# Will this change to a Trainium2 kernel pass its check?

The kernel runs 4 model parts in a row (aimv2, gmlpb, mamba370, rnnt) on the 8 cores of one Trainium2 chip. It is written with Tile and Bass and kept as a source tree under src/, which a build step joins into one file. The check builds it, runs it in the instruction-level simulator with the race detector on, and compares the outputs with a reference. The source before the change passes.

## The change

~~~diff
--- a/src/aimv2/attend.py
+++ b/src/aimv2/attend.py
@@ -54,9 +54,9 @@
             last = nc.tensor.transpose(ps[:, 128 * t:128 * t + 128], k["mixn"][:, t, :], k["ident"][:])
         self.mix_free = k.pe(last)
         k.pe.hold(nc.vector, self.mix_free)
-        for blk, lo, cols, core, cores, off, w in CLASSES:
+        for blk, lo, cols, name, core, cores, off, w in CLASSES:
             if blk == b:
-                out, cells = k["send1"][:, core:core + cores, off:off + w], ps[:, lo:lo + cols]
+                out, cells = k[name][:, core:core + cores, off:off + w], ps[:, lo:lo + cols]
                 if w == A:
                     out, cells = out.rearrange("p c (i j) -> p c i j", i=STEPS), cells.rearrange("p (i c j) -> p c i j", i=STEPS, c=CORES)
                 else:
--- a/src/aimv2/attention.py
+++ b/src/aimv2/attention.py
@@ -42,9 +42,9 @@
             feed.take(PIECES[i])
         norm.run(between)
         own = own_rows(k, k.io[XT + 4])
-        k.pool.hold(nc.sync, k.pool(nc.gpsimd.memset(k["h0"][:], 0.0)))
+        nc.gpsimd.memset(k["h0"][:], 0.0)
         rows = vectors.load(k, k.io[XT + 5])
-        k.stream.issue("gu5")
+        k.stream.issue("up4")
         feed.add(project(k, 0, 2, norm, k.bank[2], scaled[0]), project(k, 1, 2, norm, k.bank[3], scaled[1]))
         feed.drain()
         k.act.hold(nc.tensor)
@@ -58,7 +58,7 @@
         k.act.hold(nc.tensor)
         k.pe.hold(nc.gpsimd)
         permute(k)
-        k.stream.issue("down01")
+        k.stream.issue("down00")
         attend.weights(0, 0)
         for b in range(3):
             for g in range(3):
@@ -67,11 +67,12 @@
                 elif b < 2:
                     attend.weights(b + 1, 0)
                 if g == 0 and b:
-                    attend.place(b - 1)
+                    placed = attend.place(b - 1)
                 attend.products(b, g, lambda r: scores.step(1 + r % 2, b + 1))
             attend.normalize(b)
         end = attend.place(2)
-        finished(k, "send1", (k.dve, end))
+        finished(k, "send1a", (k.dve, placed))
+        finished(k, "send1b", (k.dve, end))
         finished(k, list(vectors.PLAN), (k.io[XT + 5], rows))
         finished(k, ["xo_0", "xo_1", "gm_0", "gm_1"], (k.io[XT + 4], own))
 
--- a/src/aimv2/config.py
+++ b/src/aimv2/config.py
@@ -6,7 +6,8 @@
 BLOCKS = [(0, 512), (512, 512), (1024, 256)]
 VTILES = [(0, 4), (4, 4), (8, 2)]
 GROUPS = [(0, 4), (4, 4), (8, 2)]
-CLASSES = [(0, 0, 480, 0, 8, 0, A), (0, 480, 32, 0, 8, A, B), (1, 0, 256, 0, 8, AB, C), (1, 256, 256, 0, 4, ABC, D), (2, 0, 256, 4, 4, ABC, D)]
+CLASSES = [(0, 0, 480, "send1a", 0, 8, 0, A), (0, 480, 32, "send1a", 0, 8, A, B), (1, 0, 256, "send1a", 0, 8, AB, C),
+           (1, 256, 256, "send1b", 0, 4, 0, D), (2, 0, 256, "send1b", 4, 4, 0, D)]
 GROUP_TOKENS = [(0, ABC), (ABC, D)]
 HID_GROUPS = [(0, 3), (3, 3), (6, 3), (9, 3), (12, 3), (15, 3), (18, 3), (21, 1)]
 
--- a/src/aimv2/dense.py
+++ b/src/aimv2/dense.py
@@ -2,25 +2,36 @@
 from src.aimv2.gate_up import gate_up
 from src.aimv2.project import norm, project
 from src.common.dims import ACT, GELU, LN_EXP, SILU
+from src.common.feed import warm
 from src.common.section import finished, section
 from src.gmlpb import dense_in
 from src.gmlpb.loads import constants
+from src.gmlpb.position import Turn
 from src.mamba370 import weights
-ISSUE = {1: "win0", 2: "down11", 3: "wout0", 5: "wzv", 6: "mwo00", 7: "mwo01"}
+ISSUE = {1: "win2", 2: "down10", 3: "down12", 5: "wout1", 6: "wpg", 7: "mwo00"}
 def dense(k):
     nc = k.nc
     with section(k, "aimv2_dense"):
         rows = constants(k, k.io[0])
         ready = k.act(nc.scalar.activation(k["hf"][:, 1:2], k["hdt"][:, 1:2], ACT.Exp))
         added, c = project(k)
-        k.stream.issue("win1")
+        k.stream.issue("down02")
+        turn = Turn(k)
+        turn.tiles(k.bank[4:6])
         ready = norm(k, added, c)
         nc.scalar.preload_act_table_set(SILU)
+        for _ in range(2):
+            copied = turn.copy(nc.scalar, k.act)
         ready = gate_up(k, ready, lambda g: k.stream.issue(ISSUE[g]) if g in ISSUE else None)
         nc.scalar.preload_act_table_set(LN_EXP)
+        copied[0].hold(nc.tensor, copied[1])
         ready = down_first(k, 0, k.bank[4], ready)
+        turn.tiles([k.bank[5], k.bank[7]])
+        warm(k, k.bank[3], 6)
         ready = dense_in.norm_in(k, ready, [k.bank[6]])
         nc.scalar.preload_act_table_set(GELU)
+        for _ in range(2):
+            copied = turn.copy(nc.scalar, k.act)
         k.io[0].hold(nc.tensor, rows)
         k.io[0].hold(nc.vector, rows)
         done = dense_in.second_half(k, ready, k.bank[0:3])
@@ -29,11 +40,17 @@
         ready = dense_in.rstd_second(k, c)
         send = dense_in.scale_second(k, ready)
         finished(k, "gvn", (k.dve, send))
-        finished(k, ["bank0", "bank1", "bank2"], (k.act, done[2]), (k.pe, k.pe.n))
         nc.scalar.preload_act_table_set(GELU)
         banks = [k.bank[b] for b in (3, 6, 7, 5)]
+        copied[0].hold(nc.tensor, copied[1])
         counts = dense_in.first_half(k, banks)
+        k.act.hold(nc.tensor, done[2])
+        turn.tiles(k.bank[0:3] + [k.bank[4]])
         dense_in.gelu_first(k, counts, banks)
-        weights.fold(k)
-        down_first(k, 1, k.bank[4])
+        for _ in range(4):
+            turned = turn.copy(nc.vector, k.dve)
+        finished(k, "wposT", turned, (k.act, copied[1]))
+        finished(k, ["bank0", "bank1", "bank2"], turned, (k.pe, k.pe.n))
+        weights.halves(k)
+        weights.fold(k, 0)
 
--- a/src/aimv2/loads.py
+++ b/src/aimv2/loads.py
@@ -19,14 +19,14 @@
     lane.dma(k.nc.sync.dma_start(out=k["wqkv"][:, :, i, :], in_=k.ins[f"aimv2_w_{'qkv'[i]}"].rearrange("(k p) n -> p k n", p=128)))
 def own_rows(k, lane):
     nc, x, g = k.nc, k.ins["aimv2_x"], k.ins["aimv2_g_m"]
-    pid = nc.sync.partition_id()
+    pid = nc.gpsimd.partition_id()
     abc, d = k["xo_0"], k["xo_1"]
-    lane.dma(nc.sync.dma_start(out=abc[0:A, :], in_=x[0:480, :].rearrange("(i r) f -> i r f", i=10)[:, bass.ds(pid * 6, 6), :]))
+    lane.dma(nc.gpsimd.dma_start(out=abc[0:A, :], in_=x[0:480, :].rearrange("(i r) f -> i r f", i=10)[:, bass.ds(pid * 6, 6), :]))
     for out, lo, hi, n in ((abc[A:AB, :], 480, 512, B), (abc[AB:ABC, :], 512, 768, C)):
-        lane.dma(nc.sync.dma_start(out=out, in_=x[lo:hi, :][bass.ds(pid * n, n), :]))
+        lane.dma(nc.gpsimd.dma_start(out=out, in_=x[lo:hi, :][bass.ds(pid * n, n), :]))
     for n in range(2):
-        lane.dma(nc.sync.dma_start(out=d[D * n:D * n + D, :], in_=x[768:1280, 512 * n:512 * n + 512][bass.ds(pid * D, D), :]))
-        lane.dma(nc.sync.dma_start(out=k["gm_1"][D * n:D * n + D, :], in_=g[512 * n:512 * n + 512].partition_broadcast(D)))
-    lane.dma(nc.sync.dma_start(out=k["gm_0"][:], in_=g.partition_broadcast(ABC)))
+        lane.dma(nc.gpsimd.dma_start(out=d[D * n:D * n + D, :], in_=x[768:1280, 512 * n:512 * n + 512][bass.ds(pid * D, D), :]))
+        lane.dma(nc.gpsimd.dma_start(out=k["gm_1"][D * n:D * n + D, :], in_=g[512 * n:512 * n + 512].partition_broadcast(D)))
+    lane.dma(nc.gpsimd.dma_start(out=k["gm_0"][:], in_=g.partition_broadcast(ABC)))
     return lane.n
 
--- a/src/aimv2/plan.py
+++ b/src/aimv2/plan.py
@@ -1,7 +1,7 @@
 from src.aimv2.config import DIM, T
 from src.common.arena import RECV
 from src.common.arena import WORK as W
-from src.common.dims import ABC, BF16, F32, OWN
+from src.common.dims import ABC, BF16, D, F32, OWN
 XT, XN, PT = 5, 4, 8
 PLAN = {
     "hT": (W, [128, 8, T], BF16),
@@ -21,11 +21,13 @@
     "nmb0": (W + 48128, [128, 512], BF16),
     "nmb1": (W + 49152, [128, 512], BF16),
     "mixn": (W + 50176, [128, 4, 128], BF16),
-    "send1": (W + 51200, [128, 8, OWN], BF16),
+    "send1a": (W + 51200, [128, 8, ABC], BF16),
+    "send1b": (W + 52736, [128, 8, D], BF16),
     "mx": (W + 53760, [128, 10, 4], F32),
     "nm": (W + 53920, [128, 10], F32),
     "rinv": (W + 53984, [128, 12], F32),
-    "recv1": (RECV, [128, 8, OWN], BF16),
+    "recv1a": (RECV, [128, 8, ABC], BF16),
+    "recv1b": (RECV + 1536, [128, 8, D], BF16),
     "x1_0": (W, [ABC, DIM], F32),
     "x1_1": (W + 4096, [128, 512], F32),
     "h2_0": (W + 6144, [ABC, DIM], BF16),
--- a/src/aimv2/project.py
+++ b/src/aimv2/project.py
@@ -2,19 +2,19 @@
 from src.common.flips import flip, flip_out
 from src.common.norms import rstd
 def project(k):
-    nc, pe, dve, recv = k.nc, k.pe, k.dve, k["recv1"]
+    nc, pe, dve = k.nc, k.pe, k.dve
     x0, x1 = k["x1_0"], k["x1_1"]
     out = []
     for n in range(2):
         for h in range(8):
             k.stream.ready(nc.tensor, f"wo{h // 4}")
-            last = nc.tensor.matmul(k.bank[n][0:ABC, :], recv[:, h, 0:ABC], k[f"wo{h // 4}"][:, h % 4, 512 * n:512 * n + 512], start=h == 0, stop=h == 7)
+            last = nc.tensor.matmul(k.bank[n][0:ABC, :], k["recv1a"][:, h, :], k[f"wo{h // 4}"][:, h % 4, 512 * n:512 * n + 512], start=h == 0, stop=h == 7)
         pe.hold(nc.vector, pe(last))
         cols = slice(512 * n, 512 * n + 512)
         out.append(dve(nc.vector.tensor_tensor(x0[:, cols], k.bank[n][0:ABC, :], k["xo_0"][:, cols], ALU.add)))
     for h in range(8):
         for n in range(2):
-            last = nc.tensor.matmul(k.bank[2][D * n:D * n + D, :], recv[:, h, ABC:ABC + D], k[f"wo{h // 4}"][:, h % 4, 512 * n:512 * n + 512], start=h == 0, stop=h == 7)
+            last = nc.tensor.matmul(k.bank[2][D * n:D * n + D, :], k["recv1b"][:, h, :], k[f"wo{h // 4}"][:, h % 4, 512 * n:512 * n + 512], start=h == 0, stop=h == 7)
     c = pe(last)
     for j in range(2):
         k.stream.release(f"wo{j}", pe, c)
--- a/src/common/arena.py
+++ b/src/common/arena.py
@@ -7,7 +7,8 @@
 WORK = 22 * KB
 RING = 86 * KB
 SLOT = 8 * KB
-SLOTS = 15
+SLOTS = 14
+EXTRA = RING + SLOT * SLOTS
 class Arena:
     def __init__(self, nc):
         self.nc = nc
--- a/src/common/exchange.py
+++ b/src/common/exchange.py
@@ -1,6 +1,9 @@
-def send(kit, out, src, pattern, rearrange=False):
-    with kit.tc.collective(replica_groups=[list(range(8))], shared_outs=[out], sems=1) as cc:
-        how = {"rearrange": pattern} if rearrange else {"repeat": pattern}
-        inc = cc.remote_dma_broadcast_einops(out, src, remote_sem=cc.sems[0], **how)
-        cc.wait_inc(cc.sems[0], inc, acquire=[out])
+def send(k, *moves):
+    with k.tc.collective(replica_groups=[list(range(8))], shared_outs=[m[0] for m in moves], sems=len(moves)) as cc:
+        counts = []
+        for sem, (out, src, pattern) in zip(cc.sems, moves):
+            how = "rearrange" if "S" in pattern.split("->")[0] else "repeat"
+            counts.append(cc.remote_dma_broadcast_einops(out, src, remote_sem=sem, **{how: pattern}))
+        for sem, count, (out, _, _) in zip(cc.sems, counts, moves):
+            cc.wait_inc(sem, count, acquire=[out])
 
--- a/src/common/outputs.py
+++ b/src/common/outputs.py
@@ -1,13 +1,12 @@
 from src.common import exchange
-from src.common.dims import A, AB, ABC, BF16, CORES, D, STEPS, rows_a
-def gather(k, name, src, shape):
-    g = k.nc.dram_tensor(name, [CORES, *shape], BF16)
-    exchange.send(k, g[:], src, "R p f -> S R p f")
-    return g
-def store(k, out, g, width, rows):
+from src.common.dims import A, AB, ABC, BF16, CORES, D, SEQ
+def gather(k, *sources):
+    out = [k.nc.dram_tensor(name, [CORES, *t.shape], BF16) for name, t in sources]
+    exchange.send(k, *[(g[:], t, "R p f -> S R p f") for g, (_, t) in zip(out, sources)])
+    return out
+def store(k, out, g, rows):
     start = k.nc.sync.dma_start
-    for c in range(CORES):
-        start(out=rows_a(out, width)[c], in_=g[c, 0:A, :].rearrange("(i j) f -> i j f", i=STEPS))
+    start(out=out[0:480, :].rearrange("(i c j) f -> c i (j f)", c=CORES, j=SEQ), in_=g[:, 0:A, :].rearrange("c (i j) f -> c i (j f)", j=SEQ))
     if rows >= AB:
         start(out=out[480:512, :].rearrange("(c r) f -> c r f", c=8), in_=g[:, A:AB, :])
     if rows >= ABC:
--- a/src/common/vectors.py
+++ b/src/common/vectors.py
@@ -18,7 +18,7 @@
     return k["cols"][:, FIRST[name]:FIRST[name] + n]
 def load(k, lane):
     nc, ins, rows = k.nc, k.ins, k["rows"]
-    start, pid = nc.sync.dma_start, nc.sync.partition_id()
+    start, pid = nc.gpsimd.dma_start, nc.gpsimd.partition_id()
     for name, lo in FIRST.items():
         if name != "taps":
             src = ins[name].rearrange("(k p) -> k p", p=128)
--- a/src/gmlpb/dense_out.py
+++ b/src/gmlpb/dense_out.py
@@ -1,6 +1,8 @@
+from src.aimv2.down import down_rest
 from src.common.dims import ABC, ALU
 from src.common.section import finished, section
 from src.mamba370.own import norm_in
+from src.mamba370.weights import tap_diagonals
 def dense_out(k):
     nc, pe, dve = k.nc, k.pe, k.dve
     with section(k, "gmlpb_out"):
@@ -16,9 +18,10 @@
         c = pe(nc.tensor.matmul(k.bank[5][0:ABC, :], k["ones"][row, 0:ABC], k["brow"][row, 0:512], start=False, stop=True))
         for h in range(2):
             k.stream.release(f"wout{h}", pe, c)
-        k.stream.issue("rdn1")
         pe.hold(nc.vector, c)
         c = dve(nc.vector.tensor_tensor(y[:], k.bank[5][0:ABC, :], k["y0_0"][:, 0:512], ALU.add))
         finished(k, "y1", (dve, c))
         finished(k, "send4", (dve, norm_in(k, c, k.bank[6])))
+        down_rest(k, k.bank[4])
+        tap_diagonals(k)
 
--- a/src/gmlpb/plan.py
+++ b/src/gmlpb/plan.py
@@ -1,9 +1,10 @@
-from src.common.arena import RECV
+from src.common.arena import EXTRA, RECV
 from src.common.arena import WORK as W
 from src.common.dims import ABC, BF16, CORES, F32
 from src.gmlpb.config import DIM, HALF, T
+WPP = [W + 12352, W + 13888, W + 16640, W + 18176, *(EXTRA + 1536 * i for i in range(4))]
 PLAN = {
-    **{f"wpp{i}": (W + 1536 * i, [ABC, CORES, ABC], BF16) for i in range(8)},
+    **{f"wpp{i}": (WPP[i], [ABC, CORES, ABC], BF16) for i in range(8)},
     "y1": (W + 15552, [ABC, DIM], BF16),
     "wposT": (W + 20480, [ABC, CORES, T], BF16),
     "gs": (W + 41728, [ABC, HALF], BF16),
--- a/src/gmlpb/position.py
+++ b/src/gmlpb/position.py
@@ -1,5 +1,4 @@
 from src.common.dims import A, AB, ABC, BF16
-from src.common.lanes import Ring
 def permute(k):
     g = k.nc.gpsimd
     for t in range(8):
@@ -12,16 +11,21 @@
         if t % 4 == 3:
             k.stream.release(name, k.pool, c)
     return c
-def turn(k):
-    nc, ring = k.nc, Ring([k.bank[6], k.bank[7]])
-    for t in range(8):
-        bank = ring.take(nc.tensor)
-        ps = bank[:].bitcast(BF16)[0:ABC, 0:768].rearrange("p (c t) -> p c t", c=8)
-        for c in range(8):
-            last = nc.tensor.transpose(ps[:, c], k[f"wpp{t}"][:, c, :], k["ident"][0:ABC, 0:ABC])
-        count = k.pe(last)
-        engine, lane = (nc.vector, k.dve) if t % 2 else (nc.scalar, k.act)
+class Turn:
+    def __init__(self, k):
+        self.k, self.done, self.open = k, 0, []
+    def tiles(self, banks):
+        k = self.k
+        for bank in banks:
+            ps, t = bank[:].bitcast(BF16)[0:ABC, 0:768].rearrange("p (c t) -> p c t", c=8), self.done
+            for c in range(8):
+                last = k.nc.tensor.transpose(ps[:, c], k[f"wpp{t}"][:, c, :], k["ident"][0:ABC, 0:ABC])
+            self.open.append((t, ps, k.pe(last)))
+            self.done += 1
+    def copy(self, engine, lane):
+        k = self.k
+        t, ps, count = self.open.pop(0)
         k.pe.hold(engine, count)
-        copy = engine.tensor_copy if t % 2 else engine.copy
-        ring.give((lane, lane(copy(k["wposT"][:, :, ABC * t:ABC * t + ABC], ps))))
+        copy = engine.copy if engine is k.nc.scalar else engine.tensor_copy
+        return lane, lane(copy(k["wposT"][:, :, ABC * t:ABC * t + ABC], ps))
 
--- a/src/gmlpb/spatial.py
+++ b/src/gmlpb/spatial.py
@@ -1,8 +1,8 @@
-from src.aimv2.down import down_rest
+from src.aimv2.down import down_first
 from src.common.dims import ABC
 from src.common.section import finished, section
 from src.gmlpb.config import TILE
-from src.mamba370.weights import tap_diagonals
+from src.mamba370.weights import fold
 def spatial(k):
     nc, pe = k.nc, k.pe
     with section(k, "gmlpb_spatial"):
@@ -22,7 +22,7 @@
         finished(k, "send3", copied[2], copied[3])
         for b in range(4):
             finished(k, f"bank{b}", (pe, pe.n), copied[b])
-        tap_diagonals(k)
-        down_rest(k, k.bank[4])
-        k.stream.issue("rup1")
+        down_first(k, 1, k.bank[4])
+        fold(k, 1)
+        fold(k, 2)
 
--- a/src/mamba370/plan.py
+++ b/src/mamba370/plan.py
@@ -10,7 +10,7 @@
     "mjunk": (W + 17920, [AB, 512], BF16),
     "send4": (W + 18944, [128, 4, AB], BF16),
     "mstats": (W + 64896, [128, 8], F32),
-    "recv4": (RECV + 8704, [128, 4, CORES, AB], BF16),
+    "recv4": (RECV + 8704, [128, CORES, 4, AB], BF16),
     "mhT": (W + 20480, [128, 4, T], BF16),
     "pre": (W + 24576, [128, 4, 516], BF16),
     "u": (W + 28704, [128, 4, T], BF16),
--- a/src/mamba370/project.py
+++ b/src/mamba370/project.py
@@ -7,8 +7,8 @@
     ready = []
     for t, (engine, lane) in enumerate(((nc.vector, k.dve), (nc.scalar, k.act), (nc.vector, k.dve), (nc.gpsimd, k.pool))):
         copy = engine.copy if engine is nc.scalar else engine.tensor_copy
-        ready.append((lane, lane(copy(hT[:, t, 0:480].rearrange("p (i c j) -> p i c j", i=STEPS, c=CORES), recv[:, t, :, 0:A].rearrange("p c (i j) -> p i c j", i=STEPS)))))
-    ready.append((k.dve, k.dve(nc.vector.tensor_copy(hT[:, :, 480:512].rearrange("p k (c j) -> p k c j", c=CORES), recv[:, :, :, A:AB]))))
+        ready.append((lane, lane(copy(hT[:, t, 0:480].rearrange("p (i c j) -> p i c j", i=STEPS, c=CORES), recv[:, :, t, 0:A].rearrange("p c (i j) -> p i c j", i=STEPS)))))
+    ready.append((k.dve, k.dve(nc.vector.tensor_copy(hT[:, :, 480:512].rearrange("p k (c j) -> p k c j", c=CORES), recv[:, :, :, A:AB].rearrange("p c k j -> p k c j")))))
     return ready
 class Project:
     def __init__(self, k, banks, conv_banks):
--- a/src/mamba370/sequence.py
+++ b/src/mamba370/sequence.py
@@ -11,6 +11,8 @@
         for lane, c in in_order(k):
             lane.hold(nc.tensor, c)
         ran = steps(k, p, k.bank[0])
+        k.pe.hold(nc.sync)
+        k.stream.issue("rdn1")
         nc.scalar.preload_act_table_set(EXP)
         p.tile(2, nc.scalar, k.act)
         p.tile(3, nc.vector, k.dve)
--- a/src/mamba370/weights.py
+++ b/src/mamba370/weights.py
@@ -1,32 +1,24 @@
 from src.common.dims import ALU
 from src.common.vectors import column
-from src.mamba370.config import Z
-def fold(k):
-    nc, dve, wf, cols, taps = k.nc, k.dve, k["wf"], column(k, "mamba370_g_a", 8), column(k, "taps", 16)
-    k.stream.ready(nc.vector, "wzv", "wpg")
+def halves(k):
+    taps = column(k, "taps", 16)
+    k.dve(k.nc.vector.tensor_scalar(taps, taps, 0.5, None, ALU.mult))
+    k.dve(k.nc.vector.tensor_scalar(k["ghalf"][:], column(k, "mamba370_g_a", 8)[:, 4:8], 0.5, None, ALU.mult))
+def fold(k, part):
+    nc, dve, wf, cols = k.nc, k.dve, k["wf"], column(k, "mamba370_g_a", 8)
+    name, src, n = ("wpg", k["wpg"], 260) if part == 2 else ("wzv", k["wzv"][:, part], 256)
+    k.stream.ready(nc.vector, name)
+    lo, g, half = 256 * part, k["ghalf"][:] if part == 0 else cols[:, 4:8], (0.5, ALU.mult) if part == 0 else (None,)
+    for kt in range(4):
+        last = nc.vector.tensor_scalar(wf[:, kt, lo:lo + n], src[:, kt, 0:n], cols[:, kt:kt + 1], half[0], ALU.mult, *half[1:])
+    dve(last)
     dve.hold(nc.vector)
-    parts = ((0, k["wzv"][:, 0], 256), (256, k["wzv"][:, 1], 256), (512, k["wpg"], 260))
-    for lo, src, n in parts:
-        for kt in range(4):
-            if lo == Z:
-                last = nc.vector.tensor_scalar(wf[:, kt, lo:lo + n], src[:, kt, 0:n], cols[:, kt:kt + 1], 0.5, ALU.mult, ALU.mult)
-            else:
-                last = nc.vector.tensor_scalar(wf[:, kt, lo:lo + n], src[:, kt, 0:n], cols[:, kt:kt + 1], None, ALU.mult)
-    dve(last)
-    dve(nc.vector.tensor_scalar(taps, taps, 0.5, None, ALU.mult))
-    half = dve(nc.vector.tensor_scalar(k["ghalf"][:], cols[:, 4:8], 0.5, None, ALU.mult))
-    dve.hold(nc.vector, half)
-    for lo, src, n in parts:
-        g = k["ghalf"][:] if lo == Z else cols[:, 4:8]
-        for kt in range(4):
-            last = nc.vector.scalar_tensor_tensor(wf[:, kt, lo:lo + n], src[:, kt + 4, 0:n], g[:, kt:kt + 1], wf[:, kt, lo:lo + n], ALU.mult, ALU.add)
-    c = dve(last)
-    for name in ("wzv", "wpg"):
-        k.stream.release(name, dve, c)
+    for kt in range(4):
+        last = nc.vector.scalar_tensor_tensor(wf[:, kt, lo:lo + n], src[:, kt + 4, 0:n], g[:, kt:kt + 1], wf[:, kt, lo:lo + n], ALU.mult, ALU.add)
+    k.stream.release(name, dve, dve(last), last=part > 0)
 def tap_diagonals(k):
     nc = k.nc
-    k.dve.hold(nc.gpsimd)
     for j in range(16):
-        last = nc.gpsimd.tensor_scalar(k["dtap"][:, j, :], k["ident"][:], column(k, "taps", 16)[:, j:j + 1], None, ALU.mult)
-    k.pool(last)
+        last = nc.vector.tensor_scalar(k["dtap"][:, j, :], k["ident"][:], column(k, "taps", 16)[:, j:j + 1], None, ALU.mult)
+    k.dve(last)
 
--- a/src/schedule.py
+++ b/src/schedule.py
@@ -5,7 +5,6 @@
 from src.common.dims import A, AB, ABC
 from src.common.section import section
 from src.gmlpb import loads as gmlpb_loads
-from src.gmlpb import position
 from src.gmlpb.dense_out import dense_out
 from src.gmlpb.spatial import spatial
 from src.mamba370 import loads as mamba_loads
@@ -18,22 +17,25 @@
     outs = k.outs
     consts.build(k)
     attention(k)
-    exchange.send(k, k["recv1"][:], k["send1"][:], "R e S t -> S e R t", rearrange=True)
-    with section(k, "gmlpb_position"):
-        position.turn(k)
+    turn = "R e S t -> S e R t"
+    exchange.send(k, (k["recv1a"][:], k["send1a"][:], turn), (k["recv1b"][:], k["send1b"][:], turn))
+    with section(k, "vectors"):
         vectors.turn(k, k.bank[4:6])
     dense(k)
-    exchange.send(k, k["recv2"][:], k["gvn"][:].rearrange("p (s f) -> p s f", s=8), "R t S f -> S t R f", rearrange=True)
+    exchange.send(k, (k["recv2"][:], k["gvn"][:].rearrange("p (s f) -> p s f", s=8), "R t S f -> S t R f"))
     spatial(k)
-    exchange.send(k, k["recv3"][:], k["send3"][:], "R f S q t -> S f R q t", rearrange=True)
+    exchange.send(k, (k["recv3"][:], k["send3"][:], "R f S q t -> S f R q t"))
     dense_out(k)
-    exchange.send(k, k["recv4"][:], k["send4"][:], "R p q l -> S p q R l")
+    exchange.send(k, (k["recv4"][:], k["send4"][:], "R p q l -> S p R q l"))
     sequence(k)
-    exchange.send(k, k["recv5"][:], k["send5"][:], "R p S f l -> S p R f l", rearrange=True)
+    exchange.send(k, (k["recv5"][:], k["send5"][:], "R p S f l -> S p R f l"))
     last(k)
-    outputs.store(k, outs[0], outputs.gather(k, "y0_first", k["y0_0"][:], [ABC, 1024]), 1024, ABC)
-    outputs.store_last(k, outs[0], outputs.gather(k, "y0_last", k["y0_1"][:], [128, 512]))
-    outputs.store(k, outs[1], outputs.gather(k, "y1_all", k["y1"][:], [ABC, 512]), 512, ABC)
-    outputs.store(k, outs[2], outputs.gather(k, "y2_all", k["y2"][:], [AB, 1024]), 1024, AB)
-    outputs.store(k, outs[3], outputs.gather(k, "y3_all", k["y3"][:], [A, 512]), 512, A)
+    first, rest, y1 = outputs.gather(k, ("y0_first", k["y0_0"][:]), ("y0_rest", k["y0_1"][:]), ("y1_all", k["y1"][:]))
+    outputs.store(k, outs[0], first, ABC)
+    outputs.store_last(k, outs[0], rest)
+    outputs.store(k, outs[1], y1, ABC)
+    y2, = outputs.gather(k, ("y2_all", k["y2"][:]))
+    outputs.store(k, outs[2], y2, AB)
+    y3, = outputs.gather(k, ("y3_all", k["y3"][:]))
+    outputs.store(k, outs[3], y3, A)
 
~~~

## Review

The diff moves the loads in src/common/vectors.py from nc.sync to nc.gpsimd and keeps vectors.turn on bank4 and bank5 in src/schedule.py. The question is which tiles these functions use.

~~~text
$ cat -n src/common/vectors.py | sed -n '1,70p'
1	import concourse.bass as bass
2	from src.common.arena import CONST
3	from src.common.dims import BF16, F32
4	from src.common.flips import flip, flip_out
5	FIRST = {"gmlpb_g_a0": 0, "gmlpb_b_a0": 4, "mamba370_g_a": 8, "mamba370_g_o": 16, "taps": 32, "rnnt_g_m": 48, "rnnt_b_m": 52, "rnnt_b_mup": 56}
6	ROWS = 72
7	PLAN = {
8	    "rows": (CONST + 3488, [ROWS, 128], BF16),
9	    "cols": (CONST + 3744, [128, ROWS], F32),
10	    "urows": (CONST + 4032, [16, 96], BF16),
11	    "ucols": (CONST + 4224, [96, 16], F32),
12	    "skip": (CONST + 4288, [128, 2], BF16),
13	    "hdt": (CONST + 4320, [4, 8], BF16),
14	    "hf": (CONST + 4352, [4, 8], F32),
15	    "h0": (CONST + 4384, [128, 128], BF16),
16	}
17	def column(k, name, n):
18	    return k["cols"][:, FIRST[name]:FIRST[name] + n]
19	def load(k, lane):
20	    nc, ins, rows = k.nc, k.ins, k["rows"]
21	    start, pid = nc.sync.dma_start, nc.sync.partition_id()
22	    for name, lo in FIRST.items():
23	        if name != "taps":
24	            src = ins[name].rearrange("(k p) -> k p", p=128)
25	            lane.dma(start(out=rows[lo:lo + src.shape[0], :], in_=src))
26	    taps, lo = ins["mamba370_taps"], FIRST["taps"]
27	    for f in range(2):
28	        lane.dma(start(out=rows[lo + 4 * f:lo + 4 * f + 4, :], in_=taps[:, bass.ds(pid * 256 + 128 * f, 128)]))
29	        lane.dma(start(out=rows[lo + 8 + 4 * f:lo + 12 + 4 * f, :], in_=taps[:, 2048 + 128 * f:2176 + 128 * f]))
30	    lane.dma(start(out=k["urows"][:], in_=ins["gmlpb_b_in0"][0:1536].rearrange("(u p) -> u p", p=96)))
31	    for h in range(4):
32	        out = k["skip"][64 * (h % 2):64 * (h % 2) + 64, h // 2:h // 2 + 1]
33	        lane.dma(start(out=out, in_=ins["mamba370_skip"][h:h + 1].partition_broadcast(64), allow_slow_non_contiguous=True))
34	    for i, n in enumerate(("dt_bias", "a_log")):
35	        lane.dma(start(out=k["hdt"][:, i:i + 1], in_=ins[f"mamba370_{n}"].unsqueeze(1), allow_slow_non_contiguous=True))
36	    for g in range(4):
37	        lane.dma(start(out=k["h0"][32 * g:32 * g + 6, :], in_=ins["rnnt_h0"][:, 128 * g:128 * g + 128]))
38	    return lane.n
39	def turn(k, banks):
40	    view, c = flip(k, banks[0], k["rows"], ROWS, 1)
41	    flip_out(k, k["cols"][:].unsqueeze(1), view, c)
42	    view, c = flip(k, banks[1], k["urows"], 16, 1, 96)
43	    flip_out(k, k["ucols"][:].unsqueeze(1), view, c)
44	    k.dve(k.nc.vector.tensor_copy(k["hf"][:, 0:1], k["hdt"][:, 0:1]))
~~~

Lines 36 to 37 write parts of h0 by DMA, and urows, skip, hdt and rows ride the same start; with the diff that start is on nc.gpsimd, behind a memset of h0 that lost its wait. The question is what the docs say about a DMA issued behind an unfinished write of its own engine.

~~~text
$ grep -rnE '(same engine|same-engine|program order|in order|pipelin|drain|retire|posted|DMA queue|dma_start)' docs
(library or docs, not printed)
~~~

The printed doc lines did not show whether a DMA queued behind an unfinished write of its own engine is ordered after it; docs/trainium-docs/engines/04-gpsimd-engine.md shows that GpSimd can start DMAs. The question, for memset and the h0 DMAs, is how the race detector orders them.

~~~text
$ grep -rnE '([Rr]ace.?detect|happens.before|same.engine|program order|semaphore race|SemaphoreRace|data race|vector.clock)' lib/concourse
(library or docs, not printed)
~~~

The grep showed many simulator lines that did not say how the race detector orders a DMA after a memset, and pointed to lib/concourse/race_detector.pyi line 42. The question is what that stub says, around and after that line, about one engine's consecutive accesses and DMAs.

~~~text
$ cat -n lib/concourse/race_detector.pyi | sed -n '1,80p'
(library or docs, not printed)
~~~

The stub names a PSUM bank conflict between unordered engines but those lines did not show how a memset and a DMA of one engine are ordered. The question, from the attention.py hunk, is what nc.gpsimd and nc.sync run between the h0 memset, own_rows, vectors.load and permute.

~~~text
$ cat -n src/aimv2/attention.py | sed -n '1,80p'
1	from src.aimv2.attend import Attend
2	from src.aimv2.loads import own_rows, qkv_weight
3	from src.aimv2.norm import Norm
4	from src.aimv2.plan import XT
5	from src.aimv2.qkv import gains, project, scale_weight, values
6	from src.aimv2.scores import Scores
7	from src.common import vectors
8	from src.common.dims import LN_EXP
9	from src.common.feed import Feed, warm
10	from src.common.section import finished, section
11	from src.gmlpb.position import permute
12	PIECES = (0, 0, 0, 3, 3, 3, 3, 3, 4, 4)
13	def attention(k):
14	    nc = k.nc
15	    with section(k, "aimv2_attention"):
16	        norm = Norm(k, k.bank[0:2])
17	        nc.scalar.preload_act_table_set(LN_EXP)
18	        norm.load(0)
19	        ga, w = k.io[XT], k.io[XT + 1:]
20	        ga.dma(nc.sync.dma_start(out=k["garows"][:], in_=k.ins["aimv2_g_a"].rearrange("(k p) -> k p", p=128)))
21	        norm.load(1)
22	        norm.load(2)
23	        norm.load(3)
24	        qkv_weight(k, 0, w[0])
25	        norm.load(4)
26	        qkv_weight(k, 1, w[1])
27	        warm(k, k.bank[7], 12)
28	        gains(k, ga, k.bank[2])
29	        feed, scaled = Feed(), {}
30	        def between(i):
31	            if i == 1:
32	                scaled[0] = (k.dve, scale_weight(k, 0, w[0], nc.vector, k.dve))
33	            if i == 3:
34	                scaled[1] = (k.dve, scale_weight(k, 1, w[1], nc.vector, k.dve))
35	                qkv_weight(k, 2, w[2])
36	                scaled[2] = (k.pool, scale_weight(k, 2, w[2], nc.gpsimd, k.pool))
37	                feed.add(project(k, 0, 0, norm, k.bank[2], scaled[0]), project(k, 1, 0, norm, k.bank[3], scaled[1]))
38	            if i == 6:
39	                feed.add(values(k, 0, norm, k.bank[4], scaled[2]))
40	            if i == 7:
41	                feed.add(project(k, 0, 1, norm, k.bank[2], scaled[0]), project(k, 1, 1, norm, k.bank[3], scaled[1]))
42	            feed.take(PIECES[i])
43	        norm.run(between)
44	        own = own_rows(k, k.io[XT + 4])
45	        k.pool.hold(nc.sync, k.pool(nc.gpsimd.memset(k["h0"][:], 0.0)))
46	        rows = vectors.load(k, k.io[XT + 5])
47	        k.stream.issue("gu5")
48	        feed.add(project(k, 0, 2, norm, k.bank[2], scaled[0]), project(k, 1, 2, norm, k.bank[3], scaled[1]))
49	        feed.drain()
50	        k.act.hold(nc.tensor)
51	        k.dve.hold(nc.tensor)
52	        scores = Scores(k, k.bank[0:2])
53	        attend = Attend(k, scores, [k.bank[b] for b in (2, 3, 6, 7)], k.bank[4:6])
54	        feed.add(values(k, 1, norm, k.bank[5], scaled[2]), values(k, 2, norm, k.bank[4], scaled[2]))
55	        while feed.take():
56	            scores.step(2, 0)
57	        scores.step(12, 0)
58	        k.act.hold(nc.tensor)
59	        k.pe.hold(nc.gpsimd)
60	        permute(k)
61	        k.stream.issue("down01")
62	        attend.weights(0, 0)
63	        for b in range(3):
64	            for g in range(3):
65	                if g < 2:
66	                    attend.weights(b, g + 1)
67	                elif b < 2:
68	                    attend.weights(b + 1, 0)
69	                if g == 0 and b:
70	                    attend.place(b - 1)
71	                attend.products(b, g, lambda r: scores.step(1 + r % 2, b + 1))
72	            attend.normalize(b)
73	        end = attend.place(2)
74	        finished(k, "send1", (k.dve, end))
75	        finished(k, list(vectors.PLAN), (k.io[XT + 5], rows))
76	        finished(k, ["xo_0", "xo_1", "gm_0", "gm_1"], (k.io[XT + 4], own))
~~~

Lines 44 to 46 put own_rows, the h0 memset and the h0 loads on one engine after the diff, without the wait that line 45 put on nc.sync. The question is whether the docs say that an engine's own earlier write is complete when its next instruction or DMA starts.

~~~text
$ grep -rnE '([Ss]ame engine|own engine|engine'"'"'s own|own earlier|itself wait|self.wait|implicit.*(order|sync)|in.order (on|with|engine)|RAW |WAW|write-after-write|read-after-write|not wait for)' docs
(library or docs, not printed)
~~~

The grep pointed to docs/trainium-docs/engines/05-dma-engines.md lines 172 to 200, on semaphores of GpSimd's DMAs, and to docs/trainium-docs/engines/02-vector-engine.md line 325, which reports a measurement of two consecutive DVE ops with no semaphore between them, made on trn2 in the relaxed ordering mode that is its default: in two patterns the second op read stale data where the first had written. The question is what rules a GpSimd DMA brings for semaphore and order, as own_rows and vectors.load now need.

~~~text
$ cat -n docs/trainium-docs/engines/05-dma-engines.md | sed -n '140,212p'
(library or docs, not printed)
~~~

The doc lines show, for a semaphore that a Tile kernel itself attaches to a GpSimd DMA, that it has to be 0 when its counting begins, and that up to its release nothing may alter it but software-DGE DMAs of one queue and inc_swdge_sem calls for that queue. They did not show the order of a DMA after a memset. The question is who shares XT + 4 and XT + 5 of k.io, how lanes clear, and who else uses h0.

~~~text
$ grep -rnE '(\bio\b|sem_clear|semaphore|wait_ge|then_inc|gpsimd\.dma|tile_critical|"h0"|hold\(nc\.gpsimd|def (dma|hold|__call__|section|finished))' src
src/aimv2/norm.py:17:        self.ready[i] = self.k.io[i % XT].n
src/aimv2/norm.py:22:            k.io[i % XT].hold(nc.vector, self.ready[i])
src/aimv2/norm.py:27:            k.io[i % XT].hold(nc.scalar, self.ready[i])
src/aimv2/norm.py:39:        k.io[i % XT].hold(nc.vector, self.ready[i])
src/aimv2/dense.py:13:        rows = constants(k, k.io[0])
src/aimv2/dense.py:24:        k.io[0].hold(nc.tensor, rows)
src/aimv2/dense.py:25:        k.io[0].hold(nc.vector, rows)
src/aimv2/attention.py:19:        ga, w = k.io[XT], k.io[XT + 1:]
src/aimv2/attention.py:44:        own = own_rows(k, k.io[XT + 4])
src/aimv2/attention.py:45:        k.pool.hold(nc.sync, k.pool(nc.gpsimd.memset(k["h0"][:], 0.0)))
src/aimv2/attention.py:46:        rows = vectors.load(k, k.io[XT + 5])
src/aimv2/attention.py:59:        k.pe.hold(nc.gpsimd)
src/aimv2/attention.py:75:        finished(k, list(vectors.PLAN), (k.io[XT + 5], rows))
src/aimv2/attention.py:76:        finished(k, ["xo_0", "xo_1", "gm_0", "gm_1"], (k.io[XT + 4], own))
src/aimv2/loads.py:17:    k.io[i % XT].dma(k.nc.sync.dma_start(out=k[f"xt{i % XT}"][:], in_=k.ins["aimv2_x"][128 * i:128 * i + 128, :]))
src/common/section.py:3:def section(k, name):
src/common/section.py:8:    with k.tc.tile_critical(name=name, done=done):
src/common/section.py:18:def finished(k, names, *at):
src/common/kit.py:22:        self.io = [Lane(tc, f"io{i}") for i in range(11)]
src/common/kit.py:23:        self.lanes = [*self.engine_lanes, *self.io]
src/common/lanes.py:3:        self.sem, self.n, self.seen = tc.alloc_semaphore(name), 0, {}
src/common/lanes.py:6:    def __call__(self, inst, by=1):
src/common/lanes.py:7:        inst.then_inc(self.sem, by)
src/common/lanes.py:10:    def dma(self, inst):
src/common/lanes.py:12:    def hold(self, engine, count=None):
src/common/lanes.py:15:            engine.wait_ge(self.sem, count)
src/common/vectors.py:15:    "h0": (CONST + 4384, [128, 128], BF16),
src/common/vectors.py:37:        lane.dma(start(out=k["h0"][32 * g:32 * g + 6, :], in_=ins["rnnt_h0"][:, 128 * g:128 * g + 128]))
src/mamba370/weights.py:28:    k.dve.hold(nc.gpsimd)
src/rnnt/last.py:11:        rows = bias_rows(k, k.io[2])
src/rnnt/last.py:17:        k.io[2].hold(nc.tensor, rows)
src/rnnt/loop.py:25:    first = dve(nc.vector.tensor_copy(state[0][:], k["h0"][:]))
src/rnnt/loop.py:26:    flipped = turn(k, 0, k["h0"][:], first)
~~~

The lines show XT + 4 and XT + 5 named in attention.py alone, no clear in src, and h0 read in src/rnnt/loop.py lines 25 and 26. The question, from the relaxed ordering that docs/trainium-docs/engines/02-vector-engine.md line 325 named, is whether it also leaves a GpSimd memset and a later GpSimd DMA unordered.

~~~text
$ grep -rnE '([Rr]elaxed.?order|ordering mode|strict.?order|[Pp]ool.{0,60}(in order|one at a time|before the next)|memset.{0,80}(DMA|dma).{0,60}(wait|order|land|semaphore)|(DMA|dma_start).{0,80}(engine wrote|earlier (write|instruction)|just wrote))' docs/trainium-docs
(library or docs, not printed)
~~~

The grep pointed to docs/trainium-docs/memories/02-psum.md line 212, where the increment of a nop can come before an earlier matmul has completed, unless strict ordering is forced. An earlier grep pointed to docs/trainium-docs/programming-models/02-tile.md lines 141 to 174, on sections. The question is what a tile_critical body leaves to the kernel, as the h0 memset and DMAs stand in one.

~~~text
$ cat -n docs/trainium-docs/programming-models/02-tile.md | sed -n '112,184p'
(library or docs, not printed)
~~~

The section page, lines 116 to 170, showed that Tile puts no wait between a body's instructions, even on one engine, and leaves their order to the kernel. The question, for the h0 memset and the DMAs of vectors.load, is whether src/common/lanes.py lets dma, hold or the call add a wait unseen in the diff.

~~~text
$ cat -n src/common/lanes.py | sed -n '1,45p'
1	class Lane:
2	    def __init__(self, tc, name):
3	        self.sem, self.n, self.seen = tc.alloc_semaphore(name), 0, {}
4	    def restart(self):
5	        self.n, self.seen = 0, {}
6	    def __call__(self, inst, by=1):
7	        inst.then_inc(self.sem, by)
8	        self.n += by
9	        return self.n
10	    def dma(self, inst):
11	        return self(inst, 16)
12	    def hold(self, engine, count=None):
13	        count = self.n if count is None else count
14	        if count > self.seen.get(engine.engine, 0):
15	            engine.wait_ge(self.sem, count)
16	            self.seen[engine.engine] = count
17	class Ring:
18	    def __init__(self, items):
19	        self.items, self.turn = list(items), -1
20	        self.credit = [None] * len(self.items)
21	    def restart(self):
22	        self.credit = [None] * len(self.items)
23	    def take(self, *engines):
24	        self.turn += 1
25	        credit = self.credit[self.turn % len(self.items)]
26	        for lane, count in credit or ():
27	            for engine in engines:
28	                lane.hold(engine, count)
29	        return self.items[self.turn % len(self.items)]
30	    def give(self, *credit, back=0):
31	        self.credit[(self.turn - back) % len(self.items)] = credit
~~~

Lines 6 to 16 of src/common/lanes.py show that only hold emits a wait there; dma only adds 16 to its lane, so the memset is left without increment or wait. The question, from the hunks that move own_rows, send1 and wpp, is where xo_0, gm_0 and the tiles near W + 12352 lie.

~~~text
$ cat -n src/aimv2/plan.py | sed -n '1,60p'
1	from src.aimv2.config import DIM, T
2	from src.common.arena import RECV
3	from src.common.arena import WORK as W
4	from src.common.dims import ABC, BF16, F32, OWN
5	XT, XN, PT = 5, 4, 8
6	PLAN = {
7	    "hT": (W, [128, 8, T], BF16),
8	    "wqkv": (W + 20480, [128, 8, 3, 128], BF16),
9	    "qT": (W + 26624, [128, T], BF16),
10	    "kT": (W + 29184, [128, T], BF16),
11	    "v": (W + 31744, [128, 10, 132], BF16),
12	    "garows": (W + 34400, [8, 128], BF16),
13	    "ga": (W + 34400 + 256, [128, 8], F32),
14	    "stats1": (W + 34688, [128, 2, 16], F32),
15	    "junk0": (W + 34816, [128, DIM], BF16),
16	    "junk1": (W + 36864, [128, DIM], BF16),
17	    **{f"xn{i}": (W + 38912 + 2048 * i, [128, DIM], BF16) for i in range(XN)},
18	    **{f"xt{i}": (W + 47104 + 2048 * i, [128, DIM], BF16) for i in range(XT)},
19	    **{f"pT{i}": (W + 38912 + 1024 * i, [128, 512], BF16) for i in range(PT)},
20	    "diag": (W + 47104, [128, 4, 128], BF16),
21	    "nmb0": (W + 48128, [128, 512], BF16),
22	    "nmb1": (W + 49152, [128, 512], BF16),
23	    "mixn": (W + 50176, [128, 4, 128], BF16),
24	    "send1": (W + 51200, [128, 8, OWN], BF16),
25	    "mx": (W + 53760, [128, 10, 4], F32),
26	    "nm": (W + 53920, [128, 10], F32),
27	    "rinv": (W + 53984, [128, 12], F32),
28	    "recv1": (RECV, [128, 8, OWN], BF16),
29	    "x1_0": (W, [ABC, DIM], F32),
30	    "x1_1": (W + 4096, [128, 512], F32),
31	    "h2_0": (W + 6144, [ABC, DIM], BF16),
32	    "h2_1": (W + 8192, [128, 512], BF16),
33	    "h2T": (W + 9216, [128, 8, OWN], BF16),
34	    "y0_0": (W + 12352, [ABC, DIM], BF16),
35	    "y0_1": (W + 14400, [128, 512], BF16),
36	    "stats2": (W + 15424, [128, 16], F32),
37	    "hid": (W + 32768, [128, 22, OWN], BF16),
38	    "sg0": (W + 39808, [128, 3, OWN], BF16),
39	    "sg1": (W + 40768, [128, 3, OWN], BF16),
40	    "xo_0": (W + 59136, [ABC, DIM], BF16),
41	    "xo_1": (W + 61184, [128, 512], BF16),
42	    "gm_0": (W + 62208, [ABC, DIM], BF16),
43	    "gm_1": (W + 64256, [128, 512], BF16),
44	}
~~~

The plan put xo_0 to gm_1 at W + 59136 and up, above the last xt tile's end, W + 57344; y0_0 starts at W + 12352, where wpp0 now lies, inside hT. Still open, besides hunks not followed here, is the h0 order on nc.gpsimd in attention.py and vectors.py. The question for the check is whether that order alone counts.

## Verdict

1. The change moves own_rows and vectors.load from nc.sync to nc.gpsimd, drops the memset's increment and its wait, splits send1, moves wpp and reshapes the weight and bank work.
2. Before, attention.py line 45 counted the h0 memset on k.pool and held nc.sync for it, so the four h0 DMAs of vectors.py lines 36 to 37 started after the zeros had landed.
3. Now the memset increments nothing. vectors.load puts DMAs on the same engine and calls no hold; lanes.py lines 10 to 15 show that dma only adds an increment and that hold alone emits a wait.
4. Both stand in a tile_critical body (section.py line 8), where the Tile page says that Tile puts no wait between two instructions of the body, even on one engine. The memset writes the bytes of rows 32g to 32g+5 that the DMAs write too.
5. Closed: attention.py alone names XT + 4 and XT + 5, so the GpSimd semaphore rule finds no stray increment there; xo_0 to gm_1 lie above the xt tiles.
6. Open: wpp0 and wpp1 against y0, the bank order in dense.py, the stream's issue order with 14 slots, and the split collective were not followed to their ends.
7. The memset against the h0 DMAs weighs most: issue order alone does not show that the write is complete, so the detector likely reports a data race.

Forecast: data race.

## The check

~~~text
tile_stack_aimv2_gmlpb_mamba370_rnnt.py: 50 modules, 1703 lines
E   concourse.bass_interp.WorkerRaceCondition: Worker process crashed during simulation: 1 (exit code 1), 2 (exit code 1), 3 (exit code 1), 4 (exit code 1), 5 (exit code 1), 6 (exit code 1), 7 (exit code 1), 8 (exit code 1)
E   Worker 1 raised bass_rust.RaceCondition: Single-core race (core 0)
E   WRITE(timed_kernel/h0_490) without proper synchronization with prior op WRITE(timed_kernel/h0_490) which is Pool instruction #31, but this WRITE is only synchronized with Pool instructions through #11. The current op is SDMA packets on SWDGE queue 0 (qPoolDynamic) engines 0,1,2,3,4,5 (#26 on engine 0).
E   Prior Instruction I-491 :  PL Memset out=[dt.bfloat16@timed_kernel/h0_490_set:[[128, 128], [1, 128]]] mode=Const constant=0  layer=timed_kernel
E   Current Instruction I-516 :  PL DMACopy out=[dt.bfloat16@timed_kernel/h0_490_set:[[128, 6], [1, 128]]] in=[dt.bfloat16@rnnt_h0_set:[[512, 6], [1, 128]]] queue=qPoolDynamic mode=Copy oob_is_err=True cce_op=AluOpType.bypass single_packet=False ant_dge_precooked=False  update:S[io10]+=16 layer=timed_kernel
E   Prior WRITE AP: PhysicalAccessPattern(ap=[[128, 128], [1, 128]], offset=0, dtype=dt.bfloat16, dynamic_ap_info=None, memref='timed_kernel/h0_490', memsetref='timed_kernel/h0_490_set', shape_register=None, bass_ap=None)
E   Current WRITE AP: PhysicalAccessPattern(ap=[[128, 6], [1, 128]], offset=0, dtype=dt.bfloat16, dynamic_ap_info=None, memref='timed_kernel/h0_490', memsetref='timed_kernel/h0_490_set', shape_register=None, bass_ap=None)
E   Shadow view of prior WRITE:217
E   Shadow view of current WRITE:310
E   Prior Instruction Traceback:
E     File "test_sim_stack_aimv2_gmlpb_mamba370_rnnt.py", line 1161, in test_tile_stack_aimv2_gmlpb_mamba370_rnnt
E       _rtest()
E     File "test_sim_stack_aimv2_gmlpb_mamba370_rnnt.py", line 867, in test_tile_stack_aimv2_gmlpb_mamba370_rnnt
E       _ret = tile_stack_aimv2_gmlpb_mamba370_rnnt_kernel(tc, ins, outs)
E     File "src/main.py:26, in tile_stack_aimv2_gmlpb_mamba370_rnnt_kernel
E       schedule__run(k)
E     File "src/schedule.py:19, in schedule__run
E       aimv2_attention__attention(k)
E     File "src/aimv2/attention.py:45, in aimv2_attention__attention
E       nc.gpsimd.memset(k["h0"][:], 0.0)
E   Current Instruction Traceback:
E     File "test_sim_stack_aimv2_gmlpb_mamba370_rnnt.py", line 1161, in test_tile_stack_aimv2_gmlpb_mamba370_rnnt
E       _rtest()
E     File "test_sim_stack_aimv2_gmlpb_mamba370_rnnt.py", line 867, in test_tile_stack_aimv2_gmlpb_mamba370_rnnt
E       _ret = tile_stack_aimv2_gmlpb_mamba370_rnnt_kernel(tc, ins, outs)
E     File "src/main.py:26, in tile_stack_aimv2_gmlpb_mamba370_rnnt_kernel
E       schedule__run(k)
E     File "src/schedule.py:19, in schedule__run
E       aimv2_attention__attention(k)
E     File "src/aimv2/attention.py:46, in aimv2_attention__attention
E       rows = common_vectors__load(k, k.io[aimv2_plan__XT + 5])
E     File "src/common/vectors.py:37, in common_vectors__load
E       lane.dma(start(out=k["h0"][32 * g:32 * g + 6, :], in_=ins["rnnt_h0"][:, 128 * g:128 * g + 128]))
E   caused by RuntimeError: in instruction I-516: OpDebugInfo(OpDebugInfoData { op_name: None, tensorizer_id: None, filename: Some("tile_stack_aimv2_gmlpb_mamba370_rnnt.py"), lineno: Some(308), bass_funcname: Some("common_vectors__load"), kernel_name: Some("test_tile_stack_aimv2_gmlpb_mamba370_rnnt:timed_kernel"), 
E   (The other workers' errors are in this exception's `raised`, and on stderr.)
1 failed
~~~

## Finding the cause

The check confirmed the h0 order as the failure: memset I-491 of attention.py line 45 and DMA I-516 of vectors.py line 37 write the same bytes, and Pool is synchronized through #11 where the memset is #31. The question is whether a counted memset and a wait on nc.gpsimd cure it.

The message names two writes of h0 on core 0: memset I-491, Pool instruction #31, from src/aimv2/attention.py line 45, and DMA I-516 on SWDGE queue 0, from src/common/vectors.py line 37. The DMA is synchronized with Pool instructions through #11 alone. Before the change the memset raised k.pool and k.pool.hold made nc.sync wait for that count before vectors.load. The change replaced this line with a bare nc.gpsimd.memset and moved the loads' start to nc.gpsimd, as if one engine's issue order were enough. Tile puts no wait between two instructions of a tile_critical body, even on one engine, and Lane.dma adds only an increment, so no wait orders the DMA into six rows after the memset.

~~~diff
--- a/src/aimv2/attention.py
+++ b/src/aimv2/attention.py
@@ -42,7 +42,7 @@
             feed.take(PIECES[i])
         norm.run(between)
         own = own_rows(k, k.io[XT + 4])
-        nc.gpsimd.memset(k["h0"][:], 0.0)
+        k.pool.hold(nc.gpsimd, k.pool(nc.gpsimd.memset(k["h0"][:], 0.0)))
         rows = vectors.load(k, k.io[XT + 5])
         k.stream.issue("up4")
         feed.add(project(k, 0, 2, norm, k.bank[2], scaled[0]), project(k, 1, 2, norm, k.bank[3], scaled[1]))
~~~

The memset raises k.pool and nc.gpsimd waits for that count before the loads, so the h0 race should be gone while the loads stay on nc.gpsimd. The kernel likely passes; the wpp, bank and stream changes were not followed to their ends and could still fail.

~~~text
tile_stack_aimv2_gmlpb_mamba370_rnnt.py: 50 modules, 1703 lines
E   concourse.bass_interp.WorkerRaceCondition: Worker process crashed during simulation: 1 (exit code 1), 2 (exit code 1), 3 (exit code 1), 4 (exit code 1), 5 (exit code 1), 6 (exit code 1), 7 (exit code 1), 8 (exit code 1)
E   Worker 1 raised bass_rust.RaceCondition: Single-core race (core 0)
E   WRITE(timed_kernel/ghalf_2014) without proper synchronization with prior op READ(timed_kernel/bs_1174) which is DVE instruction #141, but this WRITE is only synchronized with DVE instructions through #140.
E   Prior Instruction I-1879 : DVE TensorTensor wait:S[dve]>=106 out=[dt.bfloat16@timed_kernel/gvn_1873_set:[[1536, 96], [1, 1536]]] in=[dt.bfloat16@timed_kernel/gvn_1873_set:[[1536, 96], [1, 1536]], dt.bfloat16@timed_kernel/bs_1174_set:[[1536, 96], [1, 1536]]] op=AluOpType.add  update:S[dve]++1 layer=timed_kernel
E   Current Instruction I-2015 : DVE TensorScalarPtr out=[dt.float32@timed_kernel/ghalf_2014_set:[[4, 128], [1, 4]]] in=[dt.float32@timed_kernel/cols_1158_set+12:[[72, 128], [1, 4]], 0.5] op0=AluOpType.mult reverse0=False op1=AluOpType.bypass reverse1=False apply_transpose=False is_tensor_scalar_addr=False is_scalar_tensor_tensor=False is_tensor_tensor_scan=False negate_second_output=False  update:S[dve]++1 layer=timed_kernel
E   Prior READ AP: PhysicalAccessPattern(ap=[[1536, 96], [1, 1536]], offset=0, dtype=dt.bfloat16, dynamic_ap_info=None, memref='timed_kernel/bs_1174', memsetref='timed_kernel/bs_1174_set', shape_register=None, bass_ap=None)
E   Current WRITE AP: PhysicalAccessPattern(ap=[[4, 128], [1, 4]], offset=0, dtype=dt.float32, dynamic_ap_info=None, memref='timed_kernel/ghalf_2014', memsetref='timed_kernel/ghalf_2014_set', shape_register=None, bass_ap=None)
E   Shadow view of prior READ:558
E   Shadow view of current WRITE:1393
E   Prior Instruction Traceback:
E     File "test_sim_stack_aimv2_gmlpb_mamba370_rnnt.py", line 1161, in test_tile_stack_aimv2_gmlpb_mamba370_rnnt
E       _rtest()
E     File "test_sim_stack_aimv2_gmlpb_mamba370_rnnt.py", line 867, in test_tile_stack_aimv2_gmlpb_mamba370_rnnt
E       _ret = tile_stack_aimv2_gmlpb_mamba370_rnnt_kernel(tc, ins, outs)
E     File "src/main.py:26, in tile_stack_aimv2_gmlpb_mamba370_rnnt_kernel
E       schedule__run(k)
E     File "src/schedule.py:24, in schedule__run
E       aimv2_dense__dense(k)
E     File "src/aimv2/dense.py:41, in aimv2_dense__dense
E       send = gmlpb_dense_in__scale_second(k, ready)
E     File "src/gmlpb/dense_in.py:54, in gmlpb_dense_in__scale_second
E       return dve(nc.vector.tensor_tensor(vn[:], vn[:], k["bs"][:], common_dims__ALU.add))
E   Current Instruction Traceback:
E     File "test_sim_stack_aimv2_gmlpb_mamba370_rnnt.py", line 1161, in test_tile_stack_aimv2_gmlpb_mamba370_rnnt
E       _rtest()
E     File "test_sim_stack_aimv2_gmlpb_mamba370_rnnt.py", line 867, in test_tile_stack_aimv2_gmlpb_mamba370_rnnt
E       _ret = tile_stack_aimv2_gmlpb_mamba370_rnnt_kernel(tc, ins, outs)
E     File "src/main.py:26, in tile_stack_aimv2_gmlpb_mamba370_rnnt_kernel
E       schedule__run(k)
E     File "src/schedule.py:24, in schedule__run
E       aimv2_dense__dense(k)
E     File "src/aimv2/dense.py:54, in aimv2_dense__dense
E       mamba370_weights__halves(k)
E     File "src/mamba370/weights.py:6, in mamba370_weights__halves
E       k.dve(k.nc.vector.tensor_scalar(k["ghalf"][:], common_vectors__column(k, "mamba370_g_a", 8)[:, 4:8], 0.5, None, common_dims__ALU.mult))
E   caused by RuntimeError: in instruction I-2015: OpDebugInfo(OpDebugInfoData { op_name: None, tensorizer_id: None, filename: Some("tile_stack_aimv2_gmlpb_mamba370_rnnt.py"), lineno: Some(1047), bass_funcname: Some("mamba370_weights__halves"), kernel_name: Some("test_tile_stack_aimv2_gmlpb_mamba370_rnnt:timed_kernel"), 
E   (The other workers' errors are in this exception's `raised`, and on stderr.)
1 failed
~~~

The h0 race is gone; the next one is in dense.py: halves at weights.py line 6 writes ghalf while the DVE read of bs at dense_in.py line 54 is uncovered. The question, from src/mamba370/plan.py in the diff, is where ghalf, wf and dtap lie, which halves, fold and tap_diagonals write.

~~~text
$ cat -n src/mamba370/plan.py | sed -n '1,50p'
1	from src.common.arena import RECV
2	from src.common.arena import WORK as W
3	from src.common.dims import AB, BF16, CORES, F32
4	from src.mamba370.config import DIM, T
5	PLAN = {
6	    "wf": (W + 6144, [128, 4, 772], BF16),
7	    "dtap": (W + 41728, [128, 16, 128], BF16),
8	    "ghalf": (W + 46336, [128, 4], F32),
9	    "hn": (W + 16896, [AB, 512], BF16),
10	    "mjunk": (W + 17920, [AB, 512], BF16),
11	    "send4": (W + 18944, [128, 4, AB], BF16),
12	    "mstats": (W + 64896, [128, 8], F32),
13	    "recv4": (RECV + 8704, [128, CORES, 4, AB], BF16),
14	    "mhT": (W + 20480, [128, 4, T], BF16),
15	    "pre": (W + 24576, [128, 4, 516], BF16),
16	    "u": (W + 28704, [128, 4, T], BF16),
17	    "zs": (W + 32800, [128, 2, T], BF16),
18	    "xb": (W + 34848, [4, T], F32),
19	    "ab": (W + 36896, [4, T], F32),
20	    "dt": (W + 38944, [4, T], F32),
21	    "run": (W + 47872, [4, T], F32),
22	    "th0": (W + 49920, [128, T], BF16),
23	    "th1": (W + 50944, [128, T], BF16),
24	    "runc": (W + 51968, [128, 4, 4], F32),
25	    "dtc": (W + 52032, [128, 4, 4], F32),
26	    "vd": (W + 52096, [128, 4, 4, 64], BF16),
27	    "gtd": (W + 54144, [128, 4, 128], BF16),
28	    "gto": (W + 55168, [128, 768], BF16),
29	    "fdd": (W + 56704, [128, 4, 128], BF16),
30	    "fdo": (W + 57728, [128, 768], BF16),
31	    "dg": (W + 59264, [128, 4, 128], F32),
32	    **{f"ltd{i}": (W + 61312 + 1024 * i, [128, 4, 128], BF16) for i in range(2)},
33	    **{f"lto{i}": (W + (63360 if i == 0 else 4096), [128, 768], BF16) for i in range(2)},
34	    "mix": (W, [128, T], F32),
35	    "send5": (W + 2048, [128, CORES, 2, AB], BF16),
36	    "recv5": (RECV + 12800, [128, CORES, 2, AB], BF16),
37	    "mg": (W + 24576, [128, 16, AB], BF16),
38	    "sq": (W + 26624, [128, 16, AB], BF16),
39	    "y2": (W + 22528, [AB, DIM], BF16),
40	}
~~~

The question, from the diff's hunk on src/gmlpb/plan.py, is where bs lies.

~~~text
$ cat -n src/gmlpb/plan.py | sed -n '1,50p'
1	from src.common.arena import EXTRA, RECV
2	from src.common.arena import WORK as W
3	from src.common.dims import ABC, BF16, CORES, F32
4	from src.gmlpb.config import DIM, HALF, T
5	WPP = [W + 12352, W + 13888, W + 16640, W + 18176, *(EXTRA + 1536 * i for i in range(4))]
6	PLAN = {
7	    **{f"wpp{i}": (WPP[i], [ABC, CORES, ABC], BF16) for i in range(8)},
8	    "y1": (W + 15552, [ABC, DIM], BF16),
9	    "wposT": (W + 20480, [ABC, CORES, T], BF16),
10	    "gs": (W + 41728, [ABC, HALF], BF16),
11	    "bs": (W + 44800, [ABC, HALF], BF16),
12	    "brow": (W + 47872, [128, HALF], BF16),
13	    "gxn": (W + 50976, [ABC, DIM], BF16),
14	    "ghT": (W + 52000, [128, 4, ABC], BF16),
15	    "gstats": (W + 52768, [ABC, 32], F32),
16	    "gv": (W + 52896, [ABC, HALF], F32),
17	    "send3": (W + 52896, [ABC, CORES, 2, ABC], BF16),
18	    "prod": (W + 55968, [ABC, 16, ABC], BF16),
19	    "gvn": (W + 59040, [ABC, HALF], BF16),
20	    "uT": (W + 62112, [ABC, 16, ABC], BF16),
21	    "recv2": (RECV + 2560, [ABC, CORES, 192], BF16),
22	    "recv3": (RECV + 5632, [ABC, CORES, 2, ABC], BF16),
23	}
~~~

The bs read comes from scale_second in src/gmlpb/dense_in.py line 54. The question is which counts scale_second, first_half and gelu_first raise or wait for on nc.vector between that read and halves.

~~~text
$ cat -n src/gmlpb/dense_in.py | sed -n '1,80p'
1	from src.common.dims import ABC, ACT, ALU
2	from src.common.flips import flip, flip_out
3	from src.common.norms import row_stats, rstd
4	from src.common.vectors import column
5	from src.gmlpb.config import DIM, HALF, TILE, U_GROUPS
6	def _weight(k, f, n):
7	    out = []
8	    while n:
9	        step = min(n, 1024 - f % 1024)
10	        out.append((f"win{f // 1024}", f % 1024, step))
11	        f, n = f + step, n - step
12	    return out
13	def norm_in(k, ready, banks):
14	    nc, dve, act = k.nc, k.dve, k.act
15	    x, st, xn = k["y0_0"], k["gstats"], k["gxn"]
16	    act.hold(nc.vector, row_stats(k, st, x, ABC, 1, [(dve, ready)]))
17	    c = dve(nc.vector.tensor_scalar(xn[:], x[:, 0:DIM], st[:, 0:1], st[:, 2:3], ALU.subtract, ALU.mult))
18	    dve.hold(nc.tensor, c)
19	    view, c = flip(k, banks[0], xn[:], ABC, 4)
20	    return flip_out(k, k["ghT"][:], view, c, column(k, "gmlpb_g_a0", 8))
21	def second_half(k, ready, banks):
22	    nc, pe, act = k.nc, k.pe, k.act
23	    k.dve.hold(nc.tensor, ready)
24	    done = []
25	    for j in range(3):
26	        ps = banks[j]
27	        (name, c0, n), = _weight(k, HALF + 512 * j, 512)
28	        k.stream.ready(nc.tensor, name)
29	        for kt in range(4):
30	            nc.tensor.matmul(ps[0:ABC, :], k["ghT"][:, kt, :], k[name][:, kt, c0:c0 + n], start=kt == 0, stop=False)
31	        c = pe(nc.tensor.matmul(ps[0:ABC, :], k["ones"][32:33, 0:ABC], k["brow"][32:33, 512 * j:512 * j + 512], start=False, stop=True))
32	        pe.hold(nc.scalar, c)
33	        done.append(act(nc.scalar.activation(k["gv"][:, 512 * j:512 * j + 512], ps[0:ABC, :], ACT.Gelu_apprx_tanh)))
34	    return done
35	def norm_second(k, done):
36	    nc, act, dve = k.nc, k.act, k.dve
37	    v, st = k["gv"], k["gstats"]
38	    for j in range(3):
39	        act.hold(nc.vector, done[j])
40	        dve(nc.vector.bn_stats(st[:, 8 + 6 * j:14 + 6 * j], v[:, 512 * j:512 * j + 512]))
41	    dve.hold(nc.vector)
42	    return dve(nc.vector.bn_aggr(st[:, 0:2], st[:, 8:26]))
43	def rstd_second(k, ready):
44	    st = k["gstats"]
45	    return rstd(k, st[:, 2:3], st[:, 1:2], [(k.dve, ready)])
46	def scale_second(k, ready):
47	    nc, dve = k.nc, k.dve
48	    v, vn, st = k["gv"], k["gvn"], k["gstats"]
49	    k.act.hold(nc.vector, ready)
50	    dve(nc.vector.tensor_scalar(vn[:], v[:], st[:, 0:1], st[:, 2:3], ALU.subtract, ALU.mult))
51	    dve.hold(nc.vector)
52	    dve(nc.vector.tensor_tensor(vn[:], vn[:], k["gs"][:], ALU.mult))
53	    dve.hold(nc.vector)
54	    return dve(nc.vector.tensor_tensor(vn[:], vn[:], k["bs"][:], ALU.add))
55	def first_half(k, banks):
56	    nc, pe, out = k.nc, k.pe, []
57	    for g, (u0, cnt) in enumerate(U_GROUPS):
58	        ps = banks[g]
59	        for i in range(cnt):
60	            f = TILE * (u0 + i)
61	            for name, c0, n in _weight(k, f, TILE):
62	                k.stream.ready(nc.tensor, name)
63	                lo = (1024 * int(name[3]) + c0) - f
64	                o = ps[lo:lo + n, TILE * i:TILE * i + ABC]
65	                for kt in range(4):
66	                    last = nc.tensor.matmul(o, k[name][:, kt, c0:c0 + n], k["ghT"][:, kt, :], start=kt == 0, stop=kt == 3)
67	        out.append(pe(last))
68	    for j in range(3):
69	        k.stream.release(f"win{j}", pe, pe.n)
70	    return out
71	def gelu_first(k, counts, banks):
72	    for g, (u0, cnt) in enumerate(U_GROUPS):
73	        k.pe.hold(k.nc.scalar, counts[g])
74	        for i in range(cnt):
75	            last = k.nc.scalar.activation(k["uT"][:, u0 + i, :], banks[g][0:ABC, TILE * i:TILE * i + TILE], ACT.Gelu_apprx_tanh, bias=k["ucols"][:, u0 + i:u0 + i + 1])
76	        k.act(last)
~~~

The open race was raised inside the dense section. The question, from the changed src/aimv2/dense.py that the traceback names at lines 41 and 54, is what runs on nc.vector between scale_second, halves and fold, and which counts are at hand there.

~~~text
$ cat -n src/aimv2/dense.py | sed -n '12,60p'
12	def dense(k):
13	    nc = k.nc
14	    with section(k, "aimv2_dense"):
15	        rows = constants(k, k.io[0])
16	        ready = k.act(nc.scalar.activation(k["hf"][:, 1:2], k["hdt"][:, 1:2], ACT.Exp))
17	        added, c = project(k)
18	        k.stream.issue("down02")
19	        turn = Turn(k)
20	        turn.tiles(k.bank[4:6])
21	        ready = norm(k, added, c)
22	        nc.scalar.preload_act_table_set(SILU)
23	        for _ in range(2):
24	            copied = turn.copy(nc.scalar, k.act)
25	        ready = gate_up(k, ready, lambda g: k.stream.issue(ISSUE[g]) if g in ISSUE else None)
26	        nc.scalar.preload_act_table_set(LN_EXP)
27	        copied[0].hold(nc.tensor, copied[1])
28	        ready = down_first(k, 0, k.bank[4], ready)
29	        turn.tiles([k.bank[5], k.bank[7]])
30	        warm(k, k.bank[3], 6)
31	        ready = dense_in.norm_in(k, ready, [k.bank[6]])
32	        nc.scalar.preload_act_table_set(GELU)
33	        for _ in range(2):
34	            copied = turn.copy(nc.scalar, k.act)
35	        k.io[0].hold(nc.tensor, rows)
36	        k.io[0].hold(nc.vector, rows)
37	        done = dense_in.second_half(k, ready, k.bank[0:3])
38	        nc.scalar.preload_act_table_set(LN_EXP)
39	        c = dense_in.norm_second(k, done)
40	        ready = dense_in.rstd_second(k, c)
41	        send = dense_in.scale_second(k, ready)
42	        finished(k, "gvn", (k.dve, send))
43	        nc.scalar.preload_act_table_set(GELU)
44	        banks = [k.bank[b] for b in (3, 6, 7, 5)]
45	        copied[0].hold(nc.tensor, copied[1])
46	        counts = dense_in.first_half(k, banks)
47	        k.act.hold(nc.tensor, done[2])
48	        turn.tiles(k.bank[0:3] + [k.bank[4]])
49	        dense_in.gelu_first(k, counts, banks)
50	        for _ in range(4):
51	            turned = turn.copy(nc.vector, k.dve)
52	        finished(k, "wposT", turned, (k.act, copied[1]))
53	        finished(k, ["bank0", "bank1", "bank2"], turned, (k.pe, k.pe.n))
54	        weights.halves(k)
55	        weights.fold(k, 0)
~~~

The plans put bs at W + 44800, shape 96 by 1536 BF16 per the message, and ghalf at W + 46336, so bs reaches W + 47872 and holds ghalf's bytes on bs's 96 partitions. dense_in.py lines 53 to 54 wait for the DVE ahead of the add, not after it; dense.py lines 41 to 55 keep its count in send. The question is whether waiting for send cures it.

The message names the read of bs by I-1879, DVE instruction #141 (src/gmlpb/dense_in.py line 54), and the write of ghalf by I-2015 (src/mamba370/weights.py line 6); the write is synchronized through #140. bs starts at W + 44800 and is 1536 * 2 = 3072 bytes a partition, so it ends at W + 47872; on bs's 96 partitions ghalf at W + 46336 lies inside. Before the change fold ran dve.hold(nc.vector) ahead of its writes, which covered the read. The change took taps and ghalf out into halves, which holds nothing, and left fold a single dve.hold, behind its first loop. The add's count is send in src/aimv2/dense.py line 41, and no line of dense between there and line 54 makes nc.vector wait for it.

~~~diff
--- a/src/aimv2/dense.py
+++ b/src/aimv2/dense.py
@@ -51,6 +51,7 @@
             turned = turn.copy(nc.vector, k.dve)
         finished(k, "wposT", turned, (k.act, copied[1]))
         finished(k, ["bank0", "bank1", "bank2"], turned, (k.pe, k.pe.n))
+        k.dve.hold(nc.vector, send)
         weights.halves(k)
         weights.fold(k, 0)
 
~~~

nc.vector waits for the count of the bs add before halves writes ghalf, so this race should be gone, without a wait for the four turn copies just issued. The kernel likely passes; the sections after dense have not been seen to run under the change and could still fail.

~~~text
tile_stack_aimv2_gmlpb_mamba370_rnnt.py: 50 modules, 1704 lines
Relative error of output 0 in the simulator: 3.386e-03
Relative error of output 1 in the simulator: 5.303e-03
Relative error of output 2 in the simulator: 7.127e-03
Relative error of output 3 in the simulator: 8.398e-03
1 passed
~~~

The fix was run again with one part left out at a time (lines of the changed kernel):
- src/aimv2/attention.py:45: needed; without it: E   concourse.bass_interp.WorkerRaceCondition: Worker process crashed during simulation: 1 (exit code 1), 2 (exit code 1), 3 (exit code 1), 4 (exit code 1), 5 (exit code 1), 6 (exit code 1), 7 (exit c
- src/aimv2/dense.py:54: needed; without it: E   concourse.bass_interp.WorkerRaceCondition: Worker process crashed during simulation: 1 (exit code 1), 2 (exit code 1), 3 (exit code 1), 4 (exit code 1), 5 (exit code 1), 6 (exit code 1), 7 (exit c

## Why

Two writes lost the wait that covered an earlier access. In src/aimv2/attention.py the h0 memset lost its k.pool count and the hold on it, while the h0 loads moved to nc.gpsimd; the first run's RaceCondition names that memset and the DMA of src/common/vectors.py line 37. With the memset counted and nc.gpsimd held for it, the second run names halves writing ghalf, whose bytes on bs's 96 partitions lie inside bs, against the DVE read of bs. Holding nc.vector for send passed; leaving out either wait failed.

The first try named wpp, bank and stream changes as open, not the weights hunk: fold had held nc.vector before writing ghalf, and halves holds nothing.

Both overwrites raced with no wait covering the earlier access, and held where the issuing engine first waited for a lane count covering it.

Read before the verdict: src/common/vectors.py:1-70, lib/concourse/race_detector.pyi:1-80, src/aimv2/attention.py:1-80, docs/trainium-docs/engines/05-dma-engines.md:140-212, docs/trainium-docs/programming-models/02-tile.md:112-184, src/common/lanes.py:1-45, src/aimv2/plan.py:1-60.
